# Will this change to a Trainium2 kernel pass its check?

The kernel runs 3 model parts in a row (glmedge, zamba, falcon3) on the 8 cores of one Trainium2 chip. It is written with Tile and Bass and kept as a source tree under src/, which a build step joins into one file. The check builds it, runs it in the instruction-level simulator with the race detector on, and compares the outputs with a reference. The source before the change passes.

## The change

~~~diff
--- a/src/common/partial.py
+++ b/src/common/partial.py
@@ -1,8 +1,8 @@
 from src.common import exchange, matmul
-def groups(k, n, b, banks, weights, features, sems):
+def groups(k, n, b, span, banks, weights, features, sems):
     pe, act, dve = sems
     message = k.t.m_part[:, n % 2]
-    for q in range(4):
+    for q in span:
         i = 4 * b + q
         ps, before = k.bank[banks[i % len(banks)]], i - len(banks)
         if before >= 0:
--- a/src/falcon3/qkv.py
+++ b/src/falcon3/qkv.py
@@ -18,7 +18,8 @@
 def project(k):
     t, s = k.t, k.s
     k.pe.wait_ge(s.x3_here, 16)
-    k.pe.wait_ge(s.fx_act, 5)
+    k.pe.wait_ge(s.kt_act, 8)
+    k.pe.wait_ge(s.kt_dve, 8)
     for i in range(2):
         k.pe.wait_ge(s.full[plan.Q[i]], plan.FULL_Q[i])
     k.pe.wait_ge(s.full[plan.WK], plan.FULL_WK)
--- a/src/falcon3/tokens.py
+++ b/src/falcon3/tokens.py
@@ -1,7 +1,7 @@
 from src.common import vectors
 from src.common.types import AF, F32, I32, OP
 def emit(k):
-    t, s, ps = k.t, k.s, k.bank[1]
+    t, s, ps = k.t, k.s, k.bank[5][:, 448:480]
     tok = t.x3[:, :, 0:64].rearrange("p m (i two) -> p m i two", two=2)[:, :, :, 1]
     gain = t.vec[:, vectors.FA:vectors.FA + 2].unsqueeze(2).to_broadcast([128, 2, 32])
     halves = lambda a: a.rearrange("p m (h i) -> p h m i", h=2)
@@ -12,9 +12,9 @@
     k.act.wait_ge(s.x3_dve, 2)
     k.act.activation(t.fsq[:], tok, AF.Square).then_inc(s.fx_act, 1)
     k.pe.wait_ge(s.fx_act, 1)
-    k.pe.wait_ge(s.kt_act, 8)
+    k.pe.wait_ge(s.x3_dve, 2)
     for m in range(2):
-        last = k.pe.matmul(ps[:, 0:32], t.ones[:], t.fsq[:, m, :], start=m == 0, stop=m == 1)
+        last = k.pe.matmul(ps, t.ones[:], t.fsq[:, m, :], start=m == 0, stop=m == 1)
     last.then_inc(s.fx_pe, 1)
     k.dve.wait_ge(s.fx_dve, 1)
     k.act.wait_ge(s.fx_pe, 1)
@@ -22,7 +22,7 @@
     for d in range(4):
         to = t.m_x3[:, 2 * d:2 * d + 2, :]
         k.dve.tensor_copy(to[:, :, 0:32].rearrange("p h (m i) -> p h m i", m=2), halves(t.sx[:])).then_inc(s.fx_dve, 1)
-        k.act.copy(to[:, :, 32:64].bitcast(F32), ps[:, 0:32].rearrange("p (h i) -> p h i", h=2)).then_inc(s.fx_act, 1)
+        k.act.copy(to[:, :, 32:64].bitcast(F32), ps.rearrange("p (h i) -> p h i", h=2)).then_inc(s.fx_act, 1)
         k.pool.tensor_copy(to[:, :, 64:96].rearrange("p h (m i) -> p h m i", m=2), halves(tok)).then_inc(s.fx_pool, 1)
     k.pool.wait_ge(s.fx_dve, 5)
     k.pool.wait_ge(s.fx_act, 5)
--- a/src/glmedge/down.py
+++ b/src/glmedge/down.py
@@ -1,18 +1,19 @@
 from src.common import exchange, norm, outputs, partial, stream, vectors
 from src.common.types import AF, OP
 from src.glmedge import plan
-def project(k, b):
+def project(k, b, span):
     t, s = k.t, k.s
-    if b == 0:
+    if (b, span[0]) == (0, 0):
         for i in range(3):
             k.pe.wait_ge(s.full[plan.WD[i]], plan.FULL_WD[i])
         k.pe.wait_ge(s.ffn_dve, 21)
     weights = lambda j: stream.view(k, plan.WD[j // 2], 2, 2048)[:, j % 2, :]
     features = [t.hid[:, j, b * 128:(b + 1) * 128] for j in range(6)]
-    partial.groups(k, b, b, (0, 1, 2, 3), weights, features, (s.down_pe, s.down_act, s.down_dve))
-    k.pool.wait_ge(s.down_act, 2 * b + 2)
-    k.pool.wait_ge(s.down_dve, 2 * b + 2)
-    exchange.send(k, exchange.PART, b, t.m_part[:, b % 2, :, 0:256], s.part_sent[b % 2])
+    partial.groups(k, b, b, span, (0, 1, 2, 3), weights, features, (s.down_pe, s.down_act, s.down_dve))
+    if span[-1] == 3:
+        k.pool.wait_ge(s.down_act, 2 * b + 2)
+        k.pool.wait_ge(s.down_dve, 2 * b + 2)
+        exchange.send(k, exchange.PART, b, t.m_part[:, b % 2, :, 0:256], s.part_sent[b % 2])
 def add(k, b):
     t, s, cols, ps = k.t, k.s, slice(b * 128, (b + 1) * 128), k.bank[6 + b % 2]
     k.pe.wait_ge(s.recv[exchange.PART][b], 16)
@@ -39,7 +40,8 @@
     k.pool.wait_ge(s.x2_dve, 3 * b + 3)
     exchange.send(k, exchange.X2, b, k.t.m_x2[:, b, :], s.sent)
 def store(k, b):
-    k.pe.wait_ge(k.s.bc_act, 7 + b)
+    k.pe.wait_ge(k.s.bc_act, (7, 7, 9)[b])
+    k.pe.wait_ge(k.s.out_act, b)
     k.pe.wait_ge(k.s.x2_dve, 3 * b + 1)
     outputs.turn(k, 0, b, k.t.x2, k.bank[5][:])
     outputs.send(k, 0, b)
--- a/src/schedule.py
+++ b/src/schedule.py
@@ -9,6 +9,7 @@
 from src.zamba import loads as zloads
 from src.zamba import oproj as zoproj
 from src.zamba import prep as zprep
+FRONT, REAR = (0, 1), (2, 3)
 def start(k):
     vectors.gain(k)
     for b in range(3):
@@ -16,7 +17,7 @@
     vectors.angles(k)
     stream.emit(k, loads.first(k))
     vectors.load(k)
-    stream.emit(k, loads.rest(k) + zloads.loads(k) + floads.loads(k) + zloads.last(k) + floads.last(k))
+    stream.emit(k, loads.rest(k) + zloads.early(k) + zloads.gate(k) + floads.loads(k) + floads.last(k))
     k.act.preload_act_table_set(norm.TABLE)
     consts.emit(k)
     prep.gain(k)
@@ -75,32 +76,36 @@
         ffn.project(k, j)
         ffn.activate(k, j)
     zprep.emit(k)
-    for b in range(3):
-        down.project(k, b)
-        if b > 0:
-            down.add(k, b - 1)
-            if b > 1:
-                down.hand_over(k, 0)
+    down.project(k, 0, FRONT + REAR)
+    down.project(k, 1, FRONT + REAR)
+    down.add(k, 0)
+    down.project(k, 2, FRONT)
+    down.hand_over(k, 0)
+    down.project(k, 2, REAR)
+    down.add(k, 1)
 def zamba_front(k):
     project.statistics(k, 0)
-    project.project(k, 0)
+    project.project(k, 0, 0)
+    down.hand_over(k, 1)
+    project.project(k, 0, 1)
     dt.project(k, 0)
     down.add(k, 2)
     down.tell(k)
     project.spread(k, 0)
     project.scale(k, 0)
-    down.hand_over(k, 1)
-    down.store(k, 0)
     project.statistics(k, 1)
+    project.project(k, 1, 0)
     down.hand_over(k, 2)
-    project.project(k, 1)
+    for b in range(2):
+        down.store(k, b)
+    project.project(k, 1, 1)
     dt.project(k, 1)
     project.spread(k, 1)
     project.scale(k, 1)
-    down.store(k, 1)
     zprep.factors(k)
     project.statistics(k, 2)
-    project.project(k, 2)
+    project.project(k, 2, 0)
+    project.project(k, 2, 1)
     dt.project(k, 2)
     dt.softplus(k)
     project.spread(k, 2)
@@ -112,72 +117,73 @@
     dt.turn(k)
     for i in range(4, 6):
         conv.convolve(k, i)
-    project.gate(k, 0, 0)
-    project.gate(k, 0, 1)
     link.products(k)
-def zamba_back(k):
+    for part in range(2):
+        project.gate(k, 0, part)
     for r in range(3):
         link.values(k, r)
+def zamba_back(k):
+    turn = lambda *which: [keys.turn(k, i) for i in which]
     for g in range(2):
         scan.fade(k, 0, g, 0)
-        keys.turn(k, g)
     project.gate_silu(k, 0)
     project.gate(k, 1, 0)
     scan.mix(k, 0, 0)
     scan.mix(k, 0, 1)
     gate.emit(k, 0)
-    for b in range(3):
-        outputs.arrived(k, 0, b)
     scan.fade(k, 1, 0, 0)
     scan.fade(k, 1, 0, 1)
-    keys.turn(k, 2)
+    turn(0, 1)
+    zoproj.project(k, 0, FRONT)
+    gate.sums(k, 0)
+    zoproj.project(k, 0, REAR)
+    for b in range(3):
+        outputs.arrived(k, 0, b)
+    scan.fade(k, 1, 1, 0)
+    turn(2)
+    scan.fade(k, 1, 1, 1)
+    turn(3)
     project.gate(k, 1, 1)
-    scan.fade(k, 1, 1, 0)
-    keys.turn(k, 3)
-    gate.sums(k, 0)
-    zoproj.project(k, 0)
-    scan.fade(k, 1, 1, 1)
     project.gate_silu(k, 1)
-    project.gate(k, 2, 0)
     scan.mix(k, 1, 0)
     scan.mix(k, 1, 1)
     gate.emit(k, 1)
-    keys.turn(k, 4)
-    keys.turn(k, 5)
+    for part in range(2):
+        project.gate(k, 2, part)
+    project.gate_silu(k, 2)
+    zoproj.add(k, 0)
+    turn(4, 5)
+    tokens.emit(k)
     for r in range(3):
         scan.fade(k, 2, 0, r)
-        keys.turn(k, 6 + r)
-    project.gate(k, 2, 1)
+        turn(6 + r)
+    zoproj.project(k, 1, FRONT)
     gate.sums(k, 1)
-    zoproj.project(k, 1)
-    project.gate_silu(k, 2)
-    for b in range(9, 13):
-        keys.turn(k, b)
-    zoproj.add(k, 0)
+    zoproj.project(k, 1, REAR)
+    zoproj.store(k, 0)
+    turn(9, 10, 11, 12)
     scan.mix(k, 2, 0)
-    for b in range(13, 16):
-        keys.turn(k, b)
-    tokens.emit(k)
-    zoproj.store(k, 0)
+    turn(13, 14, 15)
+    fqkv.statistics(k)
+    fqkv.project(k)
+    fqkv.rotate(k)
     for r in range(3):
         scan.fade(k, 2, 1, r)
     scan.mix(k, 2, 1)
     gate.emit(k, 2)
-    fqkv.statistics(k)
-    fqkv.project(k)
-    fqkv.rotate(k)
-    gate.sums(k, 2)
-    zoproj.project(k, 2)
     attend.scores(k)
     attend.softmax(k)
     zoproj.add(k, 1)
+    zoproj.project(k, 2, FRONT)
+    gate.sums(k, 2)
+    attend.turn(k)
+    zoproj.project(k, 2, REAR)
+    attend.mix(k)
+    foproj.project(k)
     zoproj.store(k, 1)
-    attend.turn(k)
-    attend.mix(k)
-    zoproj.add(k, 2)
-    foproj.project(k)
     for b in range(2):
         outputs.arrived(k, 1, b)
+    zoproj.add(k, 2)
     zoproj.store(k, 2)
     final.emit(k)
 def run(tc, ins, outs):
--- a/src/zamba/gate.py
+++ b/src/zamba/gate.py
@@ -30,6 +30,10 @@
     if b == 0:
         k.pe.wait_ge(s.bc_act, 9)
         k.pe.wait_ge(s.out_act, 3)
+    else:
+        k.pe.wait_ge(s.bc_act, 9 + b)
+        k.pe.wait_ge(s.x3_dve, 2 * b - 1)
+        k.pe.wait_ge(s.fx_act, 5)
     norm.partial(k, k.t.gq[:], ps)
     k.dve.wait_ge(s.ss_pe, 7 + b)
     k.dve.wait_ge(s.part_sent[(3 + b) % 2], 16 * ((3 + b) // 2))
--- a/src/zamba/loads.py
+++ b/src/zamba/loads.py
@@ -1,22 +1,23 @@
 import concourse.bass as bass
 from src.common import exchange, stream
 from src.zamba import plan
-def loads(k):
+def _halves(k, slots, of, free):
+    out = []
+    for i, slot in enumerate(slots):
+        to = stream.view(k, slot, 8, 512)
+        out.append((slot, free[i], [(to[:, a:a + 4, :], of[:, 8 * i + a:8 * i + a + 4, :]) for a in (0, 4)]))
+    return out
+def early(k):
     s = k.s
     u, pair = k.ins["zamba_w_u"].rearrange("(k p) c -> p k c", p=128), k.pid // 2
     to = stream.view(k, plan.PG, 16, 128)
     out = [(plan.PG, (s.oproj_pe, 3), [(to[:, :, 64 * i:64 * i + 64], u[:, :, bass.ds(pair * 64 + c, 64)]) for i, c in enumerate((4096, 4352))])]
-    wide = ((plan.V, u[:, :, bass.ds(k.pid * 512, 512)], ((s.qkv_pe, 3), (s.ffn_pe, 3))),
-            (plan.Z, k.ins["zamba_w_z"].rearrange("(k p) c -> p k c", p=128), ((s.recv[exchange.X2][2], 16), None)))
-    for slots, of, free in wide:
-        for i, slot in enumerate(slots):
-            to = stream.view(k, slot, 8, 512)
-            out.append((slot, free[i], [(to[:, a:a + 4, :], of[:, 8 * i + a:8 * i + a + 4, :]) for a in (0, 4)]))
-    return out
-def last(k):
-    of, out = k.ins["zamba_w_o"].rearrange("(j p) c -> p j c", p=128), []
+    out += _halves(k, plan.V, u[:, :, bass.ds(k.pid * 512, 512)], ((s.qkv_pe, 3), (s.ffn_pe, 3)))
+    of = k.ins["zamba_w_o"].rearrange("(j p) c -> p j c", p=128)
     for i, slot in enumerate(plan.O):
         to = stream.view(k, slot, 2, 2048)
-        out.append((slot, None, [(to[:, j], of[:, 2 * i + j]) for j in range(2)]))
+        out.append((slot, (s.ffn_pe, (7, 11)[i]), [(to[:, j], of[:, 2 * i + j]) for j in range(2)]))
     return out
+def gate(k):
+    return _halves(k, plan.Z, k.ins["zamba_w_z"].rearrange("(k p) c -> p k c", p=128), ((k.s.recv[exchange.X2][2], 16), None))
 
--- a/src/zamba/oproj.py
+++ b/src/zamba/oproj.py
@@ -1,15 +1,17 @@
 from src.common import exchange, norm, outputs, partial, stream
 from src.common.types import OP
 from src.zamba import plan
-def project(k, b):
+def project(k, b, span):
     t, s = k.t, k.s
-    if b == 0:
+    if (b, span[0]) == (0, 0):
         for slot in plan.O:
             k.pe.wait_ge(s.full[slot], plan.FULL)
         k.pe.wait_ge(s.lk_act, 3)
     k.pe.wait_ge(s.gt_dve, 4 * b + 4)
     weights = lambda j: stream.view(k, plan.O[j // 2], 2, 2048)[:, j % 2, :]
-    partial.groups(k, 3 + b, b, (6, 7), weights, [t.mg[:, b % 2, j, :] for j in range(4)], (s.zo_pe, s.zo_act, s.zo_dve))
+    partial.groups(k, 3 + b, b, span, (6, 7), weights, [t.mg[:, b % 2, j, :] for j in range(4)], (s.zo_pe, s.zo_act, s.zo_dve))
+    if span[-1] < 3:
+        return
     if b == 0:
         k.pool.wait_ge(s.credit[1], 16)
     k.pool.wait_ge(s.zo_act, 2 * b + 2)
@@ -22,7 +24,7 @@
     k.act.preload_act_table_set(norm.TABLE)
     norm.gathered(k, 9 + b, exchange.sums(k, exchange.ZPART, b), 4096, t.eps5)
     k.pe.wait_ge(s.recv[exchange.ZPART][b], 16)
-    k.pe.wait_ge(s.ss_dve, min(8 + b, 9))
+    k.pe.wait_ge(s.ss_dve, 7 + b)
     k.pe.wait_ge(s.out_act, 3 + b)
     partial.add(k, exchange.ZPART, b, ps[:, 0:256]).then_inc(s.za_pe, 1)
     norm.spread(k, 9 + b, 5, 27 + 3 * b, first=256)
@@ -33,6 +35,7 @@
     k.dve.tensor_tensor(out=t.x3[:, :, cols], in0=t.zy[:], in1=t.x2[:, :, cols], op=OP.add).then_inc(s.x3_dve, 1)
 def store(k, b):
     k.pe.wait_ge(k.s.x3_dve, 2 * b + 2)
+    k.pe.wait_ge(k.s.ss_dve, min(8 + b, 9))
     outputs.turn(k, 1, b, k.t.x3, k.bank[5][:])
     outputs.send(k, 1, b)
 
--- a/src/zamba/project.py
+++ b/src/zamba/project.py
@@ -5,27 +5,29 @@
     return stream.view(k, slots[c // 8], 8, 512)[:, c % 8, cols]
 def _x(k, c, b):
     return exchange.place(k, exchange.X2, b)[:, c // 2, c % 2 * 128:c % 2 * 128 + 128]
-def project(k, b):
+def project(k, b, part):
     s = k.s
-    if b == 0:
-        for slot in (plan.PG, *plan.V):
-            k.pe.wait_ge(s.full[slot], plan.FULL)
-        k.pe.wait_ge(s.down_act, 6)
-        k.pe.wait_ge(s.down_dve, 6)
-    elif b == 2:
-        k.pe.wait_ge(s.zu_dve, 2)
-    k.pe.wait_ge(s.recv[exchange.X2][b], 16)
-    for j in range(4):
+    if part == 0:
+        if b == 0:
+            for slot in (plan.PG, *plan.V):
+                k.pe.wait_ge(s.full[slot], plan.FULL)
+            k.pe.wait_ge(s.down_act, 6)
+            k.pe.wait_ge(s.down_dve, 6)
+        elif b == 2:
+            k.pe.wait_ge(s.zu_dve, 2)
+        k.pe.wait_ge(s.recv[exchange.X2][b], 16)
+    for j in (2 * part, 2 * part + 1):
         matmul.run(k, k.bank[b % 2][:, j * 128:(j + 1) * 128], [(_weights(k, plan.V, c, slice(j * 128, j * 128 + 128)), _x(k, c, b)) for c in range(16)])
-    w = stream.view(k, plan.PG, 16, 128)
-    matmul.run(k, k.bank[2 + b % 2][:, 0:128], [(w[:, c, :], _x(k, c, b)) for c in range(16)]).then_inc(s.zp_pe, 1)
+    if part:
+        w = stream.view(k, plan.PG, 16, 128)
+        matmul.run(k, k.bank[2 + b % 2][:, 0:128], [(w[:, c, :], _x(k, c, b)) for c in range(16)]).then_inc(s.zp_pe, 1)
 def statistics(k, b):
     k.act.wait_ge(k.s.recv[exchange.X2][b], 16)
     k.act.preload_act_table_set(norm.TABLE)
     norm.gathered(k, 6 + b, exchange.sums(k, exchange.X2, b), 2048, k.t.eps5)
 def spread(k, b):
     if b > 0:
-        k.pe.wait_ge(k.s.out_act, b)
+        k.pe.wait_ge(k.s.out_act, 2)
     norm.spread(k, 6 + b, 5, 18 + 3 * b)
 def scale(k, b):
     t, s, cols = k.t, k.s, slice(4 + b * 128, 132 + b * 128)
~~~

## Review

The diff changes the order of calls in zamba_front, where down.store and project.spread share bank 5 by the printed arguments. Which calls stand in src/schedule.py before the change, and in which order do the Zamba parts run?

~~~text
$ cat -n src/schedule.py | sed -n '60,139p'
60	        oproj.residual(k, b)
61	        if b > 0:
62	            oproj.hand_over(k, b - 1)
63	    oproj.hand_over(k, 2)
64	    oproj.tell(k)
65	    ffn.statistics(k, 0)
66	    ffn.project_block(k, 0)
67	    ffn.spread(k, 0)
68	    ffn.activate_block(k, 0)
69	    for b in (1, 2):
70	        ffn.statistics(k, b)
71	        ffn.project_block(k, b)
72	        ffn.spread(k, b)
73	        ffn.activate_block(k, b)
74	    for j in range(2, 6):
75	        ffn.project(k, j)
76	        ffn.activate(k, j)
77	    zprep.emit(k)
78	    for b in range(3):
79	        down.project(k, b)
80	        if b > 0:
81	            down.add(k, b - 1)
82	            if b > 1:
83	                down.hand_over(k, 0)
84	def zamba_front(k):
85	    project.statistics(k, 0)
86	    project.project(k, 0)
87	    dt.project(k, 0)
88	    down.add(k, 2)
89	    down.tell(k)
90	    project.spread(k, 0)
91	    project.scale(k, 0)
92	    down.hand_over(k, 1)
93	    down.store(k, 0)
94	    project.statistics(k, 1)
95	    down.hand_over(k, 2)
96	    project.project(k, 1)
97	    dt.project(k, 1)
98	    project.spread(k, 1)
99	    project.scale(k, 1)
100	    down.store(k, 1)
101	    zprep.factors(k)
102	    project.statistics(k, 2)
103	    project.project(k, 2)
104	    dt.project(k, 2)
105	    dt.softplus(k)
106	    project.spread(k, 2)
107	    project.scale(k, 2)
108	    down.store(k, 2)
109	    dt.run(k)
110	    for i in range(4):
111	        conv.convolve(k, i)
112	    dt.turn(k)
113	    for i in range(4, 6):
114	        conv.convolve(k, i)
115	    project.gate(k, 0, 0)
116	    project.gate(k, 0, 1)
117	    link.products(k)
118	def zamba_back(k):
119	    for r in range(3):
120	        link.values(k, r)
121	    for g in range(2):
122	        scan.fade(k, 0, g, 0)
123	        keys.turn(k, g)
124	    project.gate_silu(k, 0)
125	    project.gate(k, 1, 0)
126	    scan.mix(k, 0, 0)
127	    scan.mix(k, 0, 1)
128	    gate.emit(k, 0)
129	    for b in range(3):
130	        outputs.arrived(k, 0, b)
131	    scan.fade(k, 1, 0, 0)
132	    scan.fade(k, 1, 0, 1)
133	    keys.turn(k, 2)
134	    project.gate(k, 1, 1)
135	    scan.fade(k, 1, 1, 0)
136	    keys.turn(k, 3)
137	    gate.sums(k, 0)
138	    zoproj.project(k, 0)
139	    scan.fade(k, 1, 1, 1)
~~~

Lines 85-111 show spread(0), then store(0), spread(1), store(1); the changed order runs stores 0 and 1 before spread(1), and down.hand_over(1) moves between the halves of project(0). What do norm.spread and norm.gathered, called in the diff's project.py hunk, wait for and increment in src/common/norm.py?

~~~text
$ cat -n src/common/norm.py | sed -n '1,70p'
1	from src.common.types import AF, F32
2	TABLE = "natural_log_exp_and_others"
3	PLAN = [
4	    ("ss", "state", 13824, [128, 12], F32), ("rs", "state", 13888, [128, 12], F32), ("eight", "state", 13952, [128, 8], F32),
5	    ("bc", "state", 9216, [128, 6, 128], F32),
6	]
7	def gathered(k, n, parts, width, eps):
8	    k.act.wait_ge(k.s.norm_act, 3 * n - 3)
9	    k.act.activation(k.t.eight[:], parts, AF.Copy, accum_out=k.t.ss[:, n:n + 1]).then_inc(k.s.norm_act, 1)
10	    root(k, slice(n, n + 1), width, eps, 3 * n - 2)
11	def root(k, cols, width, eps, before):
12	    t, s = k.t, k.s
13	    k.act.wait_ge(s.norm_act, before)
14	    k.act.activation(t.rs[:, cols], t.ss[:, cols], AF.Ln, bias=eps[:], scale=1.0 / width).then_inc(s.norm_act, 1)
15	    k.act.wait_ge(s.norm_act, before + 1)
16	    k.act.activation(t.rs[:, cols], t.rs[:, cols], AF.Exp, scale=-0.5).then_inc(s.norm_act, 1)
17	def spread(k, n, bank, ready, count=1, first=0):
18	    t, s, ps = k.t, k.s, k.bank[bank][:, first:first + 128 * count]
19	    k.pe.wait_ge(s.norm_act, ready)
20	    k.pe.wait_ge(s.bc_act, n)
21	    for i in range(count):
22	        last = k.pe.matmul(ps[:, i * 128:(i + 1) * 128], t.rs[:, n + i:n + i + 1].to_broadcast([128, 128]), t.identf[:], start=True, stop=True)
23	    last.then_inc(s.norm_pe, count)
24	    k.act.wait_ge(s.norm_pe, n + count)
25	    k.act.copy(t.bc[:, n % 6:n % 6 + count, :], ps.rearrange("p (i t) -> p i t", i=count)).then_inc(s.bc_act, count)
26	def partial(k, squares, out, last=True):
27	    blocks = squares.shape[1]
28	    for m in range(blocks):
29	        ins = k.pe.matmul(out, squares[:, m, :], k.t.ones[:, 0:1], start=m == 0, stop=m == blocks - 1)
30	    if last:
31	        ins.then_inc(k.s.ss_pe, 1)
32	def attach(k, count, ps, message):
33	    k.dve.wait_ge(k.s.ss_pe, count)
34	    k.dve.tensor_copy(message.bitcast(F32), ps).then_inc(k.s.ss_dve, 1)
~~~

norm.spread waits at lines 19-20 for norm_act and bc_act, writes the bank columns at 22 and frees them by bc_act at 25; norm.gathered itself waits only for norm_act. How do down.add, down.hand_over and down.store in src/glmedge/down.py use these counts, x2_dve and the PSUM banks?

~~~text
$ cat -n src/glmedge/down.py | sed -n '1,60p'
1	from src.common import exchange, norm, outputs, partial, stream, vectors
2	from src.common.types import AF, OP
3	from src.glmedge import plan
4	def project(k, b):
5	    t, s = k.t, k.s
6	    if b == 0:
7	        for i in range(3):
8	            k.pe.wait_ge(s.full[plan.WD[i]], plan.FULL_WD[i])
9	        k.pe.wait_ge(s.ffn_dve, 21)
10	    weights = lambda j: stream.view(k, plan.WD[j // 2], 2, 2048)[:, j % 2, :]
11	    features = [t.hid[:, j, b * 128:(b + 1) * 128] for j in range(6)]
12	    partial.groups(k, b, b, (0, 1, 2, 3), weights, features, (s.down_pe, s.down_act, s.down_dve))
13	    k.pool.wait_ge(s.down_act, 2 * b + 2)
14	    k.pool.wait_ge(s.down_dve, 2 * b + 2)
15	    exchange.send(k, exchange.PART, b, t.m_part[:, b % 2, :, 0:256], s.part_sent[b % 2])
16	def add(k, b):
17	    t, s, cols, ps = k.t, k.s, slice(b * 128, (b + 1) * 128), k.bank[6 + b % 2]
18	    k.pe.wait_ge(s.recv[exchange.PART][b], 16)
19	    k.pe.wait_ge(s.ffn_dve, 17)
20	    if b == 2:
21	        k.pe.wait_ge(s.ss_dve, 4)
22	    partial.add(k, exchange.PART, b, ps[:, 0:256]).then_inc(s.add_pe, 1)
23	    k.dve.wait_ge(s.add_pe, b + 1)
24	    k.dve.tensor_tensor(out=t.x2[:, :, cols], in0=ps[:, 0:256].rearrange("p (m t) -> p m t", m=2), in1=t.x1[:, :, cols], op=OP.add).then_inc(s.x2_dve, 1)
25	    k.dve.wait_ge(s.x2_dve, 3 * b + 1)
26	    for m in range(2):
27	        k.dve.tensor_scalar(out=t.m_x2[:, b, m * 128:(m + 1) * 128], in0=t.x2[:, m, cols], scalar1=t.vec[:, vectors.ZA + m:vectors.ZA + m + 1], scalar2=None, op0=OP.mult).then_inc(s.x2_dve, 1)
28	    k.act.wait_ge(s.x2_dve, 3 * b + 1)
29	    k.act.wait_ge(s.ss_pe, (2, 3, 4)[b])
30	    k.act.activation(t.sq[:, b % 2], t.x2[:, :, cols], AF.Square).then_inc(s.x2_act, 1)
31	def hand_over(k, b):
32	    s, ps = k.s, k.bank[6 + b % 2]
33	    k.pe.wait_ge(s.x2_act, b + 1)
34	    norm.partial(k, k.t.sq[:, b % 2], ps[:, 256:257])
35	    norm.attach(k, 4 + b, ps[:, 256:257], k.t.m_x2[:, b, 256:])
36	    if b == 0:
37	        k.pool.wait_ge(s.credit[0], 16)
38	    k.pool.wait_ge(s.ss_dve, 4 + b)
39	    k.pool.wait_ge(s.x2_dve, 3 * b + 3)
40	    exchange.send(k, exchange.X2, b, k.t.m_x2[:, b, :], s.sent)
41	def store(k, b):
42	    k.pe.wait_ge(k.s.bc_act, 7 + b)
43	    k.pe.wait_ge(k.s.x2_dve, 3 * b + 1)
44	    outputs.turn(k, 0, b, k.t.x2, k.bank[5][:])
45	    outputs.send(k, 0, b)
46	def tell(k):
47	    k.pool.wait_ge(k.s.add_pe, 3)
48	    exchange.tell(k, 1, exchange.PART)
~~~

The diff stores through k.bank[5] and moves tokens.emit to k.bank[5] columns 448 to 480. Which lines of src name a PSUM bank, an outputs.turn, or the counters out_act and bc_act?

~~~text
$ grep -rnE 'k\.bank\[|outputs\.turn|out_act|bc_act|norm\.spread' src
src/schedule.py:30:    norm.spread(k, 0, 5, 6, 3)
src/common/norm.py:18:    t, s, ps = k.t, k.s, k.bank[bank][:, first:first + 128 * count]
src/common/norm.py:20:    k.pe.wait_ge(s.bc_act, n)
src/common/norm.py:25:    k.act.copy(t.bc[:, n % 6:n % 6 + count, :], ps.rearrange("p (i t) -> p i t", i=count)).then_inc(s.bc_act, count)
src/common/partial.py:7:        ps, before = k.bank[banks[i % len(banks)]], i - len(banks)
src/common/outputs.py:13:    k.act.copy(k.t.nat[:, b, :], half[:, 0:256]).then_inc(k.s.out_act, 1)
src/common/outputs.py:15:    k.pool.wait_ge(k.s.out_act, 3 * i + b + 1)
src/common/sems.py:5:    prep_pe prep_dve tab_dve tab_pe tab_act own_act own_pool stat_act norm_act norm_pe bc_act
src/common/sems.py:14:    out_pe out_act y_sent yo_done sent told
src/zamba/link.py:5:    places = [k.bank[6][:, 0:384], k.bank[7][:, 0:256], k.bank[7][:, 256:384]]
src/zamba/link.py:12:    t, s, half = k.t, k.s, k.bank[1 + r][:].bitcast(BF16)
src/zamba/project.py:19:        matmul.run(k, k.bank[b % 2][:, j * 128:(j + 1) * 128], [(_weights(k, plan.V, c, slice(j * 128, j * 128 + 128)), _x(k, c, b)) for c in range(16)])
src/zamba/project.py:21:    matmul.run(k, k.bank[2 + b % 2][:, 0:128], [(w[:, c, :], _x(k, c, b)) for c in range(16)]).then_inc(s.zp_pe, 1)
src/zamba/project.py:28:        k.pe.wait_ge(k.s.out_act, b)
src/zamba/project.py:29:    norm.spread(k, 6 + b, 5, 18 + 3 * b)
src/zamba/project.py:33:    k.dve.wait_ge(s.bc_act, 7 + b)
src/zamba/project.py:35:    k.dve.tensor_tensor(out=t.u[:, 0:4, cols], in0=k.bank[b % 2][:].rearrange("p (j t) -> p j t", j=4), in1=t.bc[:, b, :].unsqueeze(1).to_broadcast([128, 4, 128]), op=OP.mult).then_inc(s.zu_dve, 1)
src/zamba/project.py:36:    k.dve.tensor_tensor(out=t.u[:, 4, cols], in0=k.bank[2 + b % 2][:, 0:128], in1=t.bc[:, b, :], op=OP.mult).then_inc(s.zu_dve, 1)
src/zamba/project.py:47:        last = matmul.run(k, k.bank[0][:, j * 128:(j + 1) * 128], [(_weights(k, plan.Z, c, slice(j * 128, j * 128 + 128)), _x(k, c, b)) for c in range(16)])
src/zamba/project.py:55:    k.dve.tensor_tensor(out=t.zs[:].rearrange("p (j t) -> p j t", j=4), in0=k.bank[0][:].rearrange("p (j t) -> p j t", j=4),
src/zamba/dt.py:9:    matmul.run(k, k.bank[4][:, 8 * b:8 * b + 8], pairs).then_inc(s.dt_pe, 1)
src/zamba/dt.py:15:        k.dve.scalar_tensor_tensor(out=t.dx[:, b, :], in0=k.bank[4][:, 8 * b:8 * b + 8], scalar=t.rs[:, 6 + b:7 + b], in1=t.heads[:, 0, :], op0=OP.mult, op1=OP.add).then_inc(s.dt_dve, 1)
src/zamba/dt.py:29:    t, s, ps = k.t, k.s, k.bank[4]
src/zamba/dt.py:47:    t, s, half = k.t, k.s, k.bank[4][:].bitcast(BF16)
src/zamba/gate.py:13:    k.dve.tensor_tensor(out=t.ga[:], in0=k.bank[4][:], in1=t.skipv[:], op=OP.add).then_inc(s.gt_dve, 1)
src/zamba/gate.py:28:    s, ps = k.s, k.bank[5][:, 384 + b:385 + b]
src/zamba/gate.py:31:        k.pe.wait_ge(s.bc_act, 9)
src/zamba/gate.py:32:        k.pe.wait_ge(s.out_act, 3)
src/zamba/conv.py:8:        ps = k.bank[6 + i][0:64, 0:384]
src/zamba/conv.py:11:        ps = k.bank[i - 2][:, 0:384]
src/zamba/scan.py:10:    ps, cols, row = k.bank[2 + q % 2], slice(b * 128, b * 128 + 128), slice(r * 128, r * 128 + 128)
src/zamba/scan.py:45:        out = k.bank[4][64 * (h % 2):64 * (h % 2) + 64, h // 2 * 128:h // 2 * 128 + 128]
src/zamba/oproj.py:20:    t, s, cols, ps = k.t, k.s, slice(b * 128, (b + 1) * 128), k.bank[5]
src/zamba/oproj.py:26:    k.pe.wait_ge(s.out_act, 3 + b)
src/zamba/oproj.py:28:    norm.spread(k, 9 + b, 5, 27 + 3 * b, first=256)
src/zamba/oproj.py:29:    k.dve.wait_ge(s.bc_act, 10 + b)
src/zamba/oproj.py:36:    outputs.turn(k, 1, b, k.t.x3, k.bank[5][:])
src/glmedge/down.py:17:    t, s, cols, ps = k.t, k.s, slice(b * 128, (b + 1) * 128), k.bank[6 + b % 2]
src/glmedge/down.py:32:    s, ps = k.s, k.bank[6 + b % 2]
src/glmedge/down.py:42:    k.pe.wait_ge(k.s.bc_act, 7 + b)
(71 lines in all)
~~~

down.py shows store(b) waiting for bc_act 7+b, and bank 5 serves norm.spread, gate.sums, zoproj.add and the stores; 31 of the 71 matches were cut off. Open hazards: bank 5 overwrites, banks shared by keys and fqkv, early loads into plan.O, split groups, queue cycles. When does zamba's oproj free bank 5?

~~~text
$ cat -n src/zamba/oproj.py | sed -n '1,40p'
1	from src.common import exchange, norm, outputs, partial, stream
2	from src.common.types import OP
3	from src.zamba import plan
4	def project(k, b):
5	    t, s = k.t, k.s
6	    if b == 0:
7	        for slot in plan.O:
8	            k.pe.wait_ge(s.full[slot], plan.FULL)
9	        k.pe.wait_ge(s.lk_act, 3)
10	    k.pe.wait_ge(s.gt_dve, 4 * b + 4)
11	    weights = lambda j: stream.view(k, plan.O[j // 2], 2, 2048)[:, j % 2, :]
12	    partial.groups(k, 3 + b, b, (6, 7), weights, [t.mg[:, b % 2, j, :] for j in range(4)], (s.zo_pe, s.zo_act, s.zo_dve))
13	    if b == 0:
14	        k.pool.wait_ge(s.credit[1], 16)
15	    k.pool.wait_ge(s.zo_act, 2 * b + 2)
16	    k.pool.wait_ge(s.zo_dve, 2 * b + 2)
17	    k.pool.wait_ge(s.ss_dve, 7 + b)
18	    exchange.send(k, exchange.ZPART, b, t.m_part[:, (3 + b) % 2], s.part_sent[(3 + b) % 2])
19	def add(k, b):
20	    t, s, cols, ps = k.t, k.s, slice(b * 128, (b + 1) * 128), k.bank[5]
21	    k.act.wait_ge(s.recv[exchange.ZPART][b], 16)
22	    k.act.preload_act_table_set(norm.TABLE)
23	    norm.gathered(k, 9 + b, exchange.sums(k, exchange.ZPART, b), 4096, t.eps5)
24	    k.pe.wait_ge(s.recv[exchange.ZPART][b], 16)
25	    k.pe.wait_ge(s.ss_dve, min(8 + b, 9))
26	    k.pe.wait_ge(s.out_act, 3 + b)
27	    partial.add(k, exchange.ZPART, b, ps[:, 0:256]).then_inc(s.za_pe, 1)
28	    norm.spread(k, 9 + b, 5, 27 + 3 * b, first=256)
29	    k.dve.wait_ge(s.bc_act, 10 + b)
30	    k.dve.wait_ge(s.x3_dve, 2 * b)
31	    k.dve.tensor_tensor(out=t.zy[:], in0=ps[:, 0:256].rearrange("p (m t) -> p m t", m=2), in1=t.bc[:, 3 + b, :].unsqueeze(1).to_broadcast([128, 2, 128]), op=OP.mult).then_inc(s.x3_dve, 1)
32	    k.dve.wait_ge(s.x3_dve, 2 * b + 1)
33	    k.dve.tensor_tensor(out=t.x3[:, :, cols], in0=t.zy[:], in1=t.x2[:, :, cols], op=OP.add).then_inc(s.x3_dve, 1)
34	def store(k, b):
35	    k.pe.wait_ge(k.s.x3_dve, 2 * b + 2)
36	    outputs.turn(k, 1, b, k.t.x3, k.bank[5][:])
37	    outputs.send(k, 1, b)
~~~

Lines 24-28 and 35-36 with the diff show PE waiting for ss_dve and out_act in add, and for x3_dve and ss_dve in store, before it writes bank 5. What does src/falcon3/keys.py wait for and which banks does it write?

~~~text
$ grep -rnE '^def |bank|wait_ge|partial\.|exchange\.send|then_inc' src/falcon3/keys.py
4:def turn(k, b):
6:    half = k.bank[1][:].bitcast(BF16)
8:        k.pe.wait_ge(s.vd_dve, 1)
10:        k.pe.wait_ge(s.full[plan.K[i]], plan.FULL_K[i])
12:        k.pe.wait_ge((s.kt_act, s.kt_dve)[b % 2], (b + 1) // 2)
17:    last.then_inc(s.kt_pe, 1)
20:        k.dve.wait_ge(s.kt_pe, b + 1)
21:        k.dve.tensor_copy(out, of).then_inc(s.kt_dve, 1)
23:        k.act.wait_ge(s.kt_pe, b + 1)
24:        k.act.copy(out, of).then_inc(s.kt_act, 1)
~~~

keys.py line 6 uses bank 1 alone, line 12 makes a later turn wait for the previous turn's copy, and lines 21 and 24 raise kt_dve and kt_act. Does src/falcon3/qkv.py, whose wait the diff replaces, still cover the banks and the x3 data it reads?

~~~text
$ cat -n src/falcon3/qkv.py | sed -n '1,60p'
1	from src.common import matmul, norm, stream, vectors
2	from src.common.types import AF, AX, F32, OP
3	from src.falcon3 import plan
4	BLOCKS = (("q", 0), ("q", 256), ("k", 0), ("q", 128), ("q", 384), ("k", 128), ("v", 0), ("v", 128))
5	def statistics(k):
6	    t, s = k.t, k.s
7	    k.dve.wait_ge(s.x3_here, 16)
8	    k.dve.tensor_reduce(out=t.fss[:], in_=t.xr[:, :, 32:64].bitcast(F32).rearrange("p r i -> p i r"), axis=AX.X, op=OP.add).then_inc(s.fx_dve, 1)
9	    k.act.wait_ge(s.fx_dve, 6)
10	    k.act.preload_act_table_set(norm.TABLE)
11	    k.act.activation(t.frs[:], t.fss[:], AF.Ln, bias=t.eps6[:], scale=1.0 / 2048).then_inc(s.fx_act, 1)
12	    k.act.wait_ge(s.fx_act, 6)
13	    k.act.activation(t.frs[:], t.frs[:], AF.Exp, scale=-0.5).then_inc(s.fx_act, 1)
14	def _weights(k, name, c0, c):
15	    if name == "q":
16	        return stream.view(k, plan.Q[c // 8], 8, 512)[:, c % 8, c0:c0 + 128]
17	    return stream.view(k, plan.WK if name == "k" else plan.WV, 16, 256)[:, c, c0:c0 + 128]
18	def project(k):
19	    t, s = k.t, k.s
20	    k.pe.wait_ge(s.x3_here, 16)
21	    k.pe.wait_ge(s.fx_act, 5)
22	    for i in range(2):
23	        k.pe.wait_ge(s.full[plan.Q[i]], plan.FULL_Q[i])
24	    k.pe.wait_ge(s.full[plan.WK], plan.FULL_WK)
25	    k.pe.wait_ge(s.full[plan.WV], plan.FULL_WV)
26	    for i, (name, c0) in enumerate(BLOCKS):
27	        pairs = [(_weights(k, name, c0, c), t.xr[:, c // 2, c % 2 * 16:c % 2 * 16 + 16]) for c in range(16)]
28	        last = matmul.run(k, k.bank[1][:, 16 * i:16 * i + 16], pairs)
29	    last.then_inc(s.fx_pe, 1)
30	def rotate(k):
31	    t, s = k.t, k.s
32	    cos, sin = (t.vec[:, c:c + 1] for c in (vectors.COS, vectors.SIN))
33	    step = lambda i: i.then_inc(s.fx_dve, 1)
34	    k.dve.wait_ge(s.fx_pe, 2)
35	    k.dve.wait_ge(s.fx_act, 7)
36	    step(k.dve.tensor_tensor(out=t.fa[:], in0=k.bank[1][:, 0:128].rearrange("p (n i) -> p n i", n=8), in1=t.frs[:].unsqueeze(1).to_broadcast([128, 8, 16]), op=OP.mult))
37	    k.dve.wait_ge(s.fx_dve, 7)
38	    lo, hi = t.fa[:, 0:3, :], t.fa[:, 3:6, :]
39	    step(k.dve.tensor_scalar(out=t.ft[:, 0], in0=hi, scalar1=sin, scalar2=None, op0=OP.mult))
40	    step(k.dve.tensor_scalar(out=t.ft[:, 1], in0=lo, scalar1=sin, scalar2=None, op0=OP.mult))
41	    k.dve.wait_ge(s.fx_dve, 9)
42	    k.dve.wait_ge(s.kt_act, 8)
43	    for c, (x, op) in enumerate(((lo, OP.subtract), (hi, OP.add))):
44	        q = t.qm[:, c, :].rearrange("p (b s) -> p s b", s=34)[:, 0:2, :]
45	        step(k.dve.scalar_tensor_tensor(out=q, in0=x[:, 0:2, :], scalar=cos, in1=t.ft[:, c, 0:2, :], op0=OP.mult, op1=op))
46	        step(k.dve.scalar_tensor_tensor(out=t.kT[:, :, c, 256], in0=x[:, 2, :], scalar=cos, in1=t.ft[:, c, 2, :], op0=OP.mult, op1=op))
~~~

Line 28 writes bank 1 and the new kt_act 8 and kt_dve 8 waits answer for it, since keys.turn copies it; x3_here stays. The diff also moves tokens ahead of scan.fade(2, 0, r) and fqkv ahead of scan.fade(2, 1, r), and loads plan.O early. Which tile offsets and slots do the plans in src give?

~~~text
$ grep -rnE '^ +\("[a-z0-9_]+", "|^[A-Z][A-Z_0-9, ]* = ' src
src/main.py:2:ALL = ("core_a", "core_b", "hbm")
src/main.py:3:QUAD = ("core_a", "core_b")
src/common/norm.py:2:TABLE = "natural_log_exp_and_others"
src/common/norm.py:3:PLAN = [
src/common/norm.py:4:    ("ss", "state", 13824, [128, 12], F32), ("rs", "state", 13888, [128, 12], F32), ("eight", "state", 13952, [128, 8], F32),
src/common/norm.py:5:    ("bc", "state", 9216, [128, 6, 128], F32),
src/common/outputs.py:2:PLAN = [("nat", "state", 12288, [128, 3, 256], BF16)]
src/common/arena.py:7:FIRST, END = 16512, 229344
src/common/arena.py:8:CONST = FIRST
src/common/arena.py:9:STATE = CONST + 7168
src/common/arena.py:10:MESSAGE = STATE + 14080
src/common/arena.py:11:GATHER = MESSAGE + 17536
src/common/arena.py:12:WEIGHTS = GATHER + exchange.BYTES
src/common/arena.py:13:KEYS = WEIGHTS + stream.LATE * stream.SLOT_BYTES
src/common/arena.py:14:SCRATCH = KEYS + 18720
src/common/arena.py:15:REGIONS = {
src/common/stream.py:3:SLOTS, SLOT_BYTES, LATE = 12, 8192, 11
src/common/stream.py:4:PLAN = [
src/common/stream.py:5:    ("weights", "weights", 0, [128, LATE, SLOT_BYTES // 2], BF16),
src/common/stream.py:6:    ("late", "gather", exchange.SPARE, [128, SLOT_BYTES // 2], BF16),
src/common/consts.py:2:PLAN = [
src/common/consts.py:3:    ("ident", "const", 0, [128, 128], BF16), ("identf", "const", 256, [128, 128], F32), ("tri", "const", 768, [128, 128], F32),
src/common/consts.py:4:    ("onesf", "const", 1280, [128, 128], F32), ("ones", "const", 1792, [128, 128], BF16), ("mask", "const", 2048, [128, 128], BF16),
src/common/consts.py:6:    ("eps6", "const", 6112, [128, 1], F32), ("eps5", "const", 6144, [128, 1], F32),
src/common/consts.py:8:IDENT, PERM, TRI, MASKS, PICK, QM = 10, 12, 3, 5, 9, 10
src/common/util.py:5:F32, BF16 = mybir.dt.float32, mybir.dt.bfloat16
src/common/util.py:6:OP, AF, AX = mybir.AluOpType, mybir.ActivationFunctionType, mybir.AxisListType
src/common/util.py:7:GROUPS = [list(range(8))]
src/common/vectors.py:3:PLAN = [
src/common/vectors.py:4:    ("rows", "const", 4864, [32, 128], BF16), ("vec", "const", 5120, [128, 32], F32), ("heads", "const", 5248, [128, 3, 8], BF16),
src/common/vectors.py:5:    ("gain", "const", 5312, [128, 16], BF16), ("gainf", "const", 5344, [128, 16], F32), ("wdt", "const", 5408, [128, 16, 8], BF16),
src/common/vectors.py:6:    ("cosn", "const", 5664, [128, 3, 32], BF16), ("sinn", "const", 5856, [128, 3, 32], BF16), ("xown", "state", 12288, [128, 3, 256], BF16),
src/common/vectors.py:8:GM, ZA, GO, FA, COS, SIN, TAPS = 0, 2, 4, 8, 10, 11, 12
src/common/vectors.py:9:SMALL = 16 * 17
src/common/exchange.py:2:MIX, X1, PART, X2, ZPART = range(5)
src/common/exchange.py:3:KIND = ("mix", "x1", "part", "x2", "zpart")
src/common/exchange.py:4:TO_EACH = (False, False, True, False, True)
src/common/exchange.py:5:WIDTH = (256, 258, 258, 258, 258)
src/common/exchange.py:6:BYTES = 3 * 3 * 8 * 258 * 2
src/common/exchange.py:7:SPARE = 12384
(99 lines in all)
~~~

Those lines give the regions and 8192-byte slots, but 59 matches were cut off, including the Zamba and Falcon plans. Which scratch, message or key tiles and which slot constants W, V, Z, O, PG, K and Q does src define?

~~~text
$ grep -rnE '^ +\("(sq|hid|m_part|gq|mg|zs|ga|sx|fsq|fss|frs|xr|fa|ft|qm|m_x3|zy|x3|x2|kT|pr|sc|u|vd|lk|w|f|s|g|m|a)[a-z0-9_]*", "(scratch|message|keys|gather|state)"|^(\(?)(WD|PG|V|Z|O|K|Q|WK|WV|WO|G|U|FULL)[A-Z_, ]* = ' src
src/main.py:3:QUAD = ("core_a", "core_b")
src/common/norm.py:4:    ("ss", "state", 13824, [128, 12], F32), ("rs", "state", 13888, [128, 12], F32), ("eight", "state", 13952, [128, 8], F32),
src/common/arena.py:11:GATHER = MESSAGE + 17536
src/common/arena.py:13:KEYS = WEIGHTS + stream.LATE * stream.SLOT_BYTES
src/common/util.py:6:OP, AF, AX = mybir.AluOpType, mybir.ActivationFunctionType, mybir.AxisListType
src/common/util.py:7:GROUPS = [list(range(8))]
src/common/vectors.py:8:GM, ZA, GO, FA, COS, SIN, TAPS = 0, 2, 4, 8, 10, 11, 12
src/common/exchange.py:3:KIND = ("mix", "x1", "part", "x2", "zpart")
src/common/exchange.py:10:    ("g_mix", "gather", 0, [128, 3, 8, 256], BF16), ("g_x2", "gather", 0, [128, 3, 8, 258], BF16),
src/common/exchange.py:11:    ("g_x1", "gather", 12384, [128, 3, 8, 258], BF16), ("g_part", "gather", 24768, [128, 3, 8, 258], BF16),
src/common/exchange.py:12:    ("m_mix", "message", 0, [128, 3, 256], BF16), ("m_x1", "message", 1536, [128, 3, 258], BF16),
src/common/exchange.py:13:    ("m_x2", "message", 3104, [128, 3, 258], BF16), ("m_part", "message", 4672, [128, 2, 8, 258], BF16),
src/common/types.py:3:OP, AF, AX = mybir.AluOpType, mybir.ActivationFunctionType, mybir.AxisListType
src/common/types.py:4:GROUPS = [list(range(8))]
src/zamba/plan.py:4:    ("skipv", "scratch", 4096, [128, 512], BF16),
src/zamba/plan.py:5:    ("u", "scratch", 5120, [128, 5, 388], BF16), ("pz", "scratch", 5120, [128, 4, 512], BF16),
src/zamba/plan.py:7:    ("vd", "scratch", 16128, [128, 3, 512], BF16), ("ez", "scratch", 19200, [128, 2, 512], BF16),
src/zamba/plan.py:8:    ("ga", "state", 0, [128, 512], BF16), ("gg", "state", 1024, [128, 512], BF16), ("gq", "state", 2048, [128, 4, 128], BF16),
src/zamba/plan.py:9:    ("zy", "state", 3072, [128, 2, 128], F32), ("nrun", "state", 4096, [128, 384], BF16), ("th", "state", 4864, [128, 512], BF16),
src/zamba/plan.py:12:    ("split", "state", 6464, [128, 2, 3, 24], BF16), ("ea", "state", 6752, [128, 8], F32), ("skip", "state", 6784, [128, 4], BF16),
src/zamba/plan.py:13:    ("go", "state", 6816, [128, 4], BF16), ("run", "state", 6848, [128, 384], BF16),
src/zamba/plan.py:14:    ("mg", "message", 0, [128, 2, 4, 128], BF16),
src/zamba/plan.py:15:    ("x3", "message", 12928, [128, 2, 384], BF16),
src/zamba/plan.py:17:PG, V, Z, O = 2, (1, 3), (4, 5), (6, 7)
src/zamba/plan.py:18:FULL = 64
src/glmedge/plan.py:6:    ("x2", "state", 7680, [128, 2, 384], BF16), ("hid", "message", 12928, [128, 6, 384], BF16),
src/glmedge/plan.py:12:    ("gs", "scratch", 0, [128, 2, 384], F32), ("us", "scratch", 3072, [128, 2, 384], F32), ("silu", "scratch", 6144, [128, 2, 384], F32),
src/glmedge/plan.py:13:    ("sq", "scratch", 11776, [128, 2, 2, 128], BF16),
src/glmedge/plan.py:15:WKV, WQ, WO, WGU, WD = 0, 1, 2, 3, (9, 10, 0)
src/glmedge/plan.py:16:FULL_WD = (32, 32, 64)
src/falcon3/plan.py:5:    ("kT", "keys", 0, [128, 16, 2, 258], BF16), ("qm", "keys", 16512, [128, 2, 544], BF16), ("yo", "keys", 0, [32, 2048], BF16),
src/falcon3/plan.py:6:    ("m_x3", "message", 16000, [128, 8, 96], BF16), ("xr", "message", 14464, [128, 8, 96], BF16),
src/falcon3/plan.py:14:K, V, Q, WK, WV, O = (8, 9), (3, 2), (10, 0), 11, 1, (8, 9)
src/falcon3/plan.py:15:FULL_K, FULL_V, FULL_Q, FULL_WK, FULL_WV, FULL_O = (64, 64), (96, 96), (64, 96), 32, 96, (96, 96)
~~~

The plans put Zamba's O in slots 6 and 7 and keep x3, m_x3 and xr apart at 12928, 16000 and 14464; fss, frs, fsq and fa were not shown. The loads now free slots 6 and 7 by ffn_pe 7 and 11. Which glmedge lines read those slots and raise ffn_pe?

~~~text
$ grep -rnE 'ffn_pe|stream\.view|WGU|slot|for j in|for i in|project_block|^def |^    return' src/glmedge
src/glmedge/down.py:4:def project(k, b):
src/glmedge/down.py:7:        for i in range(3):
src/glmedge/down.py:10:    weights = lambda j: stream.view(k, plan.WD[j // 2], 2, 2048)[:, j % 2, :]
src/glmedge/down.py:11:    features = [t.hid[:, j, b * 128:(b + 1) * 128] for j in range(6)]
src/glmedge/down.py:16:def add(k, b):
src/glmedge/down.py:31:def hand_over(k, b):
src/glmedge/down.py:41:def store(k, b):
src/glmedge/down.py:46:def tell(k):
src/glmedge/layer.py:3:def run(env):
src/glmedge/layer.py:9:    return x2
src/glmedge/layer.py:10:def attention(env, keep):
src/glmedge/layer.py:60:        for i in range(3):
src/glmedge/layer.py:104:    return mixA, xo, gm, wo
src/glmedge/layer.py:105:def ffn(env, keep, mixA, xo, gm, wo, x2):
src/glmedge/layer.py:129:        for j in range(6):
src/glmedge/plan.py:15:WKV, WQ, WO, WGU, WD = 0, 1, 2, 3, (9, 10, 0)
src/glmedge/attention.py:4:def scores(k, b):
src/glmedge/attention.py:16:def softmax(k, b):
src/glmedge/attention.py:32:def transpose(k, b):
src/glmedge/attention.py:43:def mix(k, b):
src/glmedge/ffn.py:6:def _x(k, c, b):
src/glmedge/ffn.py:7:    return exchange.place(k, exchange.X1, b)[:, c // 2, c % 2 * 128:c % 2 * 128 + 128]
src/glmedge/ffn.py:8:def statistics(k, b):
src/glmedge/ffn.py:12:def spread(k, b):
src/glmedge/ffn.py:15:def project_block(k, b):
src/glmedge/ffn.py:18:        k.pe.wait_ge(s.full[plan.WGU], 32)
src/glmedge/ffn.py:19:        k.pe.wait_ge(s.full[plan.WGU + 1], 32)
src/glmedge/ffn.py:23:        w = stream.view(k, plan.WGU + up, 16, 256)
src/glmedge/ffn.py:24:        for j in range(2):
src/glmedge/ffn.py:27:    last.then_inc(s.ffn_pe, 1)
src/glmedge/ffn.py:28:def project(k, j):
src/glmedge/ffn.py:38:            k.pe.wait_ge(s.full[plan.WGU + j + up], 32)
src/glmedge/ffn.py:39:        w, ps = stream.view(k, plan.WGU + j // 2 * 2 + up, 16, 256)[:, :, j % 2 * 128:j % 2 * 128 + 128], k.bank[BANKS[j][up]]
src/glmedge/ffn.py:42:        last.then_inc(s.ffn_pe, 1)
src/glmedge/ffn.py:43:def _finish(k, step, silu, gs, us, out):
src/glmedge/ffn.py:49:def activate_block(k, b):
src/glmedge/ffn.py:54:    k.dve.wait_ge(s.ffn_pe, b + 1)
src/glmedge/ffn.py:58:def activate(k, j):
src/glmedge/ffn.py:62:        k.dve.wait_ge(s.ffn_pe, 2 * j + up)
src/glmedge/loads.py:3:def _w(k, name):
(78 lines in all)
~~~

WGU 3 and ffn.py lines 38-42 put slot 6 last under ffn_pe 7 (j 3, up 1) and slot 7 under 10 (j 5, up 0), so the waits 7 and 11 cover O. Where do the Falcon and Zamba scratch tiles lie, and by what does src/common/partial.py count?

~~~text
$ grep -rnE '^ +\("[a-zA-Z_0-9]+", "(scratch|keys)"|"f(ss|rs|sq|a|t)", |"(sx|qm|nrun|run)", |message = k.t|if q ==|before >=|wait_ge\(.*(before|part_sent)|^def groups|\(pe, |act if|message\[' src
src/common/norm.py:13:    k.act.wait_ge(s.norm_act, before)
src/common/norm.py:15:    k.act.wait_ge(s.norm_act, before + 1)
src/common/partial.py:2:def groups(k, n, b, banks, weights, features, sems):
src/common/partial.py:4:    message = k.t.m_part[:, n % 2]
src/common/partial.py:8:        if before >= 0:
src/common/partial.py:9:            k.pe.wait_ge(act if before % 2 == 0 else dve, before // 2 + 1)
src/common/partial.py:13:        last.then_inc(pe, 1)
src/common/partial.py:14:        out, of = message[:, 2 * q:2 * q + 2, 0:256], ps[:].rearrange("p (s c) -> p s c", s=2)
src/common/partial.py:15:        engine = k.act if q % 2 == 0 else k.dve
src/common/partial.py:16:        engine.wait_ge(pe, i + 1)
src/common/partial.py:18:            engine.wait_ge(k.s.part_sent[n % 2], 16 * (n // 2))
src/zamba/layer.py:122:                            nc.tensor.matmul(ps[:, (t - r) * 128:(t - r + 1) * 128], dta[:, q, h:h + 1].to_broadcast([128, 128]), env.tri[:] if q == t else env.onesf[:], start=q == 0, stop=q == t and t > r)
src/zamba/gate.py:35:    k.dve.wait_ge(s.part_sent[(3 + b) % 2], 16 * ((3 + b) // 2))
src/zamba/plan.py:3:    ("diag", "scratch", 0, [128, 5, 4, 128], BF16), ("zs", "scratch", 0, [128, 512], F32), ("sz", "scratch", 2048, [128, 2, 512], BF16),
src/zamba/plan.py:4:    ("skipv", "scratch", 4096, [128, 512], BF16),
src/zamba/plan.py:5:    ("u", "scratch", 5120, [128, 5, 388], BF16), ("pz", "scratch", 5120, [128, 4, 512], BF16),
src/zamba/plan.py:6:    ("uT", "scratch", 9216, [128, 4, 384], BF16), ("pg", "scratch", 12288, [64, 2, 384], BF16), ("link", "scratch", 13824, [128, 3, 384], BF16),
src/zamba/plan.py:7:    ("vd", "scratch", 16128, [128, 3, 512], BF16), ("ez", "scratch", 19200, [128, 2, 512], BF16),
src/zamba/plan.py:9:    ("zy", "state", 3072, [128, 2, 128], F32), ("nrun", "state", 4096, [128, 384], BF16), ("th", "state", 4864, [128, 512], BF16),
src/zamba/plan.py:13:    ("go", "state", 6816, [128, 4], BF16), ("run", "state", 6848, [128, 384], BF16),
src/zamba/scan.py:11:    if q == 0:
src/glmedge/plan.py:7:    ("p", "keys", 0, [128, 6, 384], BF16), ("pT", "keys", 4608, [128, 2, 3, 384], BF16), ("junk", "keys", 9216, [128, 2048], BF16),
src/glmedge/plan.py:8:    ("cosd", "keys", 13312, [128, 3, 128], BF16), ("sind", "keys", 14080, [128, 3, 128], BF16), ("stat", "keys", 14848, [128, 4, 6], F32),
src/glmedge/plan.py:9:    ("cosT", "scratch", 0, [128, 384], F32), ("sinT", "scratch", 1536, [128, 384], F32), ("raw", "scratch", 3072, [128, 2, 3, 128], BF16),
src/glmedge/plan.py:10:    ("ra", "scratch", 5632, [128, 3, 128], F32), ("rb", "scratch", 7168, [128, 3, 128], F32), ("rot", "scratch", 8704, [128, 3, 384], BF16),
src/glmedge/plan.py:11:    ("v", "scratch", 11008, [128, 3, 128], BF16),
src/glmedge/plan.py:12:    ("gs", "scratch", 0, [128, 2, 384], F32), ("us", "scratch", 3072, [128, 2, 384], F32), ("silu", "scratch", 6144, [128, 2, 384], F32),
src/glmedge/plan.py:13:    ("sq", "scratch", 11776, [128, 2, 2, 128], BF16),
src/falcon3/layer.py:5:    with tc.tile_pool(name="fa", bufs=1) as pool, tc.tile_pool(name="fw", bufs=2) as wk:
src/falcon3/plan.py:5:    ("kT", "keys", 0, [128, 16, 2, 258], BF16), ("qm", "keys", 16512, [128, 2, 544], BF16), ("yo", "keys", 0, [32, 2048], BF16),
src/falcon3/plan.py:8:    ("sx", "weights", S5, [128, 2, 32], BF16), ("fsq", "weights", S5 + 128, [128, 2, 32], BF16), ("fss", "weights", S5 + 256, [128, 16], F32),
src/falcon3/plan.py:9:    ("frs", "weights", S5 + 320, [128, 16], F32), ("fa", "weights", S5 + 384, [128, 8, 16], F32), ("ft", "weights", S5 + 896, [128, 2, 3, 16], F32),
~~~

partial.py lines 8-9 and 16 count by i, so a split alters no count, while sx, fsq, fss, frs, fa and ft lie in the weights at S5. attend.scores and softmax now precede zoproj.project(2), which reads slots 6 and 7 and writes banks 6 and 7. Which offsets, banks and waits do the Falcon lines use?

~~~text
$ grep -rnE 'k\.bank\[|, S[0-9]|S[0-9]+.* = |k\.pe\.wait_ge\(s\.[a-eg-z]|k\.pe\.wait_ge\(s\.fx|zo_|gt_|"weights"|^def (scores|softmax|mix|turn|project)' src/falcon3
src/falcon3/tokens.py:4:    t, s, ps = k.t, k.s, k.bank[1]
src/falcon3/tokens.py:14:    k.pe.wait_ge(s.fx_act, 1)
src/falcon3/tokens.py:15:    k.pe.wait_ge(s.kt_act, 8)
src/falcon3/final.py:12:    k.pe.wait_ge(s.fx_dve, 25)
src/falcon3/final.py:13:    k.pe.wait_ge(s.z_dve, 6)
src/falcon3/final.py:16:        ps = k.bank[bank]
src/falcon3/plan.py:3:S5, S4 = 5 * 8192, 4 * 8192
src/falcon3/plan.py:7:    ("fin", "weights", S4, [128, 8, 256], F32),
src/falcon3/plan.py:8:    ("sx", "weights", S5, [128, 2, 32], BF16), ("fsq", "weights", S5 + 128, [128, 2, 32], BF16), ("fss", "weights", S5 + 256, [128, 16], F32),
src/falcon3/plan.py:9:    ("frs", "weights", S5 + 320, [128, 16], F32), ("fa", "weights", S5 + 384, [128, 8, 16], F32), ("ft", "weights", S5 + 896, [128, 2, 3, 16], F32),
src/falcon3/plan.py:10:    ("fp", "weights", S5 + 1280, [32, 258], BF16), ("fpT", "weights", S5 + 1824, [128, 2, 32], BF16), ("fpb", "weights", S5 + 1952, [128, 32], F32),
src/falcon3/plan.py:11:    ("fnew", "weights", S5 + 2080, [128, 2, 16, 2], F32), ("fmT", "weights", S5 + 2336, [128, 2, 16, 2], BF16), ("fstat", "weights", S5 + 2464, [32, 4], F32),
src/falcon3/plan.py:12:    ("part", "weights", S5 + 2496, [128, 256], F32), ("fsum", "keys", 4096, [128, 2, 512], F32), ("fy", "keys", 8192, [128, 16, 2, 16], F32),
src/falcon3/attend.py:4:def scores(k):
src/falcon3/attend.py:6:    k.pe.wait_ge(s.const_pool, consts.QM)
src/falcon3/attend.py:7:    k.pe.wait_ge(s.kt_dve, 8)
src/falcon3/attend.py:8:    k.pe.wait_ge(s.fx_dve, 13)
src/falcon3/attend.py:11:            last = k.pe.matmul(k.bank[1][0:32, 0:257], t.qm[:, c, b * 32:b * 32 + 32], t.kT[:, b, c, 0:257], start=b + c == 0, stop=b == 15 and c == 1)
src/falcon3/attend.py:13:def softmax(k):
src/falcon3/attend.py:14:    t, s, ps, st = k.t, k.s, k.bank[1][0:32, 0:257], k.t.fstat
src/falcon3/attend.py:26:def turn(k):
src/falcon3/attend.py:28:    half, row = k.bank[1][:].bitcast(BF16), k.bank[1][:, 64:96]
src/falcon3/attend.py:29:    k.pe.wait_ge(s.fx_dve, 17)
src/falcon3/attend.py:40:def mix(k):
src/falcon3/attend.py:41:    t, s, ps = k.t, k.s, k.bank[1]
src/falcon3/attend.py:42:    k.pe.wait_ge(s.fx_dve, 19)
src/falcon3/qkv.py:18:def project(k):
src/falcon3/qkv.py:20:    k.pe.wait_ge(s.x3_here, 16)
src/falcon3/qkv.py:21:    k.pe.wait_ge(s.fx_act, 5)
src/falcon3/qkv.py:28:        last = matmul.run(k, k.bank[1][:, 16 * i:16 * i + 16], pairs)
src/falcon3/qkv.py:36:    step(k.dve.tensor_tensor(out=t.fa[:], in0=k.bank[1][:, 0:128].rearrange("p (n i) -> p n i", n=8), in1=t.frs[:].unsqueeze(1).to_broadcast([128, 8, 16]), op=OP.mult))
src/falcon3/oproj.py:4:def project(k):
src/falcon3/oproj.py:5:    t, s, ps = k.t, k.s, k.bank[1]
src/falcon3/oproj.py:6:    k.pe.wait_ge(s.fx_dve, 21)
src/falcon3/keys.py:4:def turn(k, b):
src/falcon3/keys.py:6:    half = k.bank[1][:].bitcast(BF16)
src/falcon3/keys.py:8:        k.pe.wait_ge(s.vd_dve, 1)
~~~

Falcon scratch lies in slots 4 and 5 and in keys, clear of O slots 6 and 7, and Falcon attention uses bank 1, not banks 6 and 7. The tail of the scan, the gate internals and the output helpers were not read in full. Does the check find a hazard in bank 5, the slots or the new order?

## Verdict

1. The change splits groups, reorders stores, tokens and Falcon work, and loads O early.
2. Bank 5, front: store(1) now precedes spread(1). bc_act 7 covers spread(0) (norm.py:25), out_act 1 covers store(0), and out_act 2 in spread(1) covers both stores. store(2) needs bc_act 9, which spread(2) gives.
3. Bank 5, back: sums(1) needs bc_act 10, x3_dve 1 and fx_act 5, so add(0) and the token copies are read; store(0) needs x3_dve 2 and ss_dve 8. add(1) takes ss_dve 8 and out_act 4; store(1), add(2) and store(2) need ss_dve 9.
4. Slots: WGU is 3. ffn.py:38-42 frees slot 6 at ffn_pe 7 and slot 7 at 10; the waits are 7 and 11.
5. sx and fsq lie in slot 5, which Z fills. tokens follows both gate parts of block 2, and x3_dve 2 comes after add(0), later on PE.
6. Bank 1: keys.turn is covered by kt_act 8 and kt_dve 8 before fqkv. attend uses bank 1, so project(2) in banks 6 and 7 is clear.
7. Groups: partial.py:8-9 and 16 count by i, so a split alters no count. hand_over(0) and hand_over(1) stay in ss_pe order.
8. Open: gate internals, Pool queue and output helpers were not read; a cycle there is unlikely. Weighed most is bank 5, and it holds.

Forecast: passes.

## The check

~~~text
tile_stack_glmedge_zamba_falcon3.py: 40 modules, 1517 lines
Relative error of output 0 in the simulator: 4.443e-03
Relative error of output 1 in the simulator: 6.683e-03
Relative error of output 2 in the simulator: 7.691e-03
1 passed
~~~

## What the pass rests on

The changed kernel passed with errors of 4.443e-03, 6.683e-03 and 7.691e-03. The wait in spread(1) for out_act 2 is the candidate, since store(1) precedes it; dt.project stands between them on PE. Does dt.project wait for something that would order store(1) before spread(1) anyway?

~~~text
$ cat -n src/zamba/dt.py | sed -n '1,20p'
1	from src.common import exchange, matmul
2	from src.common.types import AF, BF16, OP
3	def project(k, b):
4	    s = k.s
5	    if b == 0:
6	        k.pe.wait_ge(s.ffn_dve, 16)
7	    x = exchange.place(k, exchange.X2, b)
8	    pairs = [(x[:, c // 2, c % 2 * 128:c % 2 * 128 + 128], k.t.wdt[:, c, :]) for c in range(16)]
9	    matmul.run(k, k.bank[4][:, 8 * b:8 * b + 8], pairs).then_inc(s.dt_pe, 1)
10	def softplus(k):
11	    t, s = k.t, k.s
12	    k.dve.wait_ge(s.dt_pe, 3)
13	    k.dve.wait_ge(s.norm_act, 24)
14	    for b in range(3):
15	        k.dve.scalar_tensor_tensor(out=t.dx[:, b, :], in0=k.bank[4][:, 8 * b:8 * b + 8], scalar=t.rs[:, 6 + b:7 + b], in1=t.heads[:, 0, :], op0=OP.mult, op1=OP.add).then_inc(s.dt_dve, 1)
16	    k.act.wait_ge(s.dt_dve, 3)
17	    k.act.activation(t.dl[:], t.dx[:], AF.Abs).then_inc(s.dt_act, 1)
18	    k.act.wait_ge(s.dt_act, 1)
19	    k.act.activation(t.dl[:], t.dl[:], AF.Exp, scale=-1.0).then_inc(s.dt_act, 1)
20	    k.act.wait_ge(s.dt_act, 2)
~~~

down.store calls outputs.turn with bank 5. Which engine copies the turned block out of the bank, and from which columns?

~~~text
$ cat -n src/common/outputs.py | sed -n '1,26p'
1	from src.common.types import BF16, I32
2	PLAN = [("nat", "state", 12288, [128, 3, 256], BF16)]
3	def staging(k):
4	    return [[k.nc.dram_tensor(f"y{i}_{b}", [128, 2048], BF16, addr_space="Shared") for b in range(3)] for i in range(2)]
5	def turn(k, i, b, own, ps):
6	    half = ps.bitcast(BF16)
7	    for m in range(2):
8	        last = k.pe.transpose(half[:, m * 128:(m + 1) * 128], own[:, m, b * 128:(b + 1) * 128], k.t.ident[:])
9	    last.then_inc(k.s.out_pe, 1)
10	    k.act.wait_ge(k.s.out_pe, 3 * i + b + 1)
11	    if i == 1:
12	        k.act.wait_ge(k.s.y_sent, 48)
13	    k.act.copy(k.t.nat[:, b, :], half[:, 0:256]).then_inc(k.s.out_act, 1)
14	def send(k, i, b):
15	    k.pool.wait_ge(k.s.out_act, 3 * i + b + 1)
16	    k.pool.remote_dma_broadcast_einops(k.stage[i][b][:, :].bitcast(I32), k.t.nat[:, b, :].bitcast(I32), remote_sem=k.s.y_here[3 * i + b], local_sem=k.s.y_sent, repeat="R p c -> S p (R c)")
17	def arrived(k, i, b):
18	    k.pool.wait_ge(k.s.y_here[3 * i + b], 32)
19	    k.pool.engine_nop().then_inc(k.s.y_done[3 * i + b], 1)
20	def store(k):
21	    for i in range(2):
22	        for b in range(3):
23	            k.sp.dma_start(out=k.outs[i][b * 128:(b + 1) * 128, :], in_=k.stage[i][b][:, :])
24	    k.sp.dma_start(out=k.outs[2][:, :], in_=k.t.yo[:])
25	def done(k):
26	    s = k.s
~~~

dt.project(1) waits for nothing, and outputs.py line 13 copies bf16 columns 0 to 255 of bank 5 by ACT, which are the 512 bytes that spread(1) writes as 128 F32 columns. Does the check report the overwrite when spread(1) waits for store(0) alone, as before the change?

In the new order store(0) and store(1) both precede spread(1). The wait for out_act 2 holds PE until ACT has copied store(1) out of bank 5. With the old count b, spread(1) waits for out_act 1, which only answers for store(0). norm_act 21 comes from statistics(1), earlier on ACT than that copy, and dt.project(1) has no wait. PE should then write bank 5 at norm.py:22 while the ACT copy at outputs.py:13 reads it: a data race. spread(2) keeps its count of 2.

~~~diff
--- a/src/zamba/project.py
+++ b/src/zamba/project.py
@@ -27,7 +27,7 @@
     norm.gathered(k, 6 + b, exchange.sums(k, exchange.X2, b), 2048, k.t.eps5)
 def spread(k, b):
     if b > 0:
-        k.pe.wait_ge(k.s.out_act, 2)
+        k.pe.wait_ge(k.s.out_act, b)
     norm.spread(k, 6 + b, 5, 18 + 3 * b)
 def scale(k, b):
     t, s, cols = k.t, k.s, slice(4 + b * 128, 132 + b * 128)
~~~

The build likely succeeds, and the race detector should report a RaceCondition on PSUM bank 5 between the ACT copy at src/common/outputs.py:13 for store(1) and the PE matmul at src/common/norm.py:22 for spread(1).

~~~text
tile_stack_glmedge_zamba_falcon3.py: 40 modules, 1517 lines
E   concourse.bass_interp.WorkerRaceCondition: Worker process crashed during simulation: 1 (exit code 1), 2 (exit code 1), 3 (exit code 1), 4 (exit code 1), 5 (exit code 1), 6 (exit code 1), 7 (exit code 1), 8 (exit code 1)
E   Worker 1 raised bass_rust.PsumBankConflict: PSUM bank conflict (core 0): PE WRITE(bank5) and the earlier Activation READ(bank5) both use PSUM bank 5, partitions 0-31, and nothing orders them: the earlier instruction is Activation instruction #72 and engine PE is only synchronized with Activation instructions through #71. Two engines may not access one 2048-byte PSUM bank within the same 32-partition quadrant at the same time, reads included and whether or not their bytes overlap (here partitions 0-127 on Activation and 0-127 on PE): the bank is one single-ported RAM per partition and the hardware does not arbitrate. On trn2 the NEFF runs to completion and NRT reports TRAINIUM_NC_ERROR_TYPE_PSUM_COLLISION (NRT_EXEC_COMPLETED_WITH_ERR, code 1004), a colliding read can return corrupted data and a colliding Activation or DVE write is mostly dropped; measured for every pairing of a PE write, an Activation read or write and a DVE read or write in one block, clean across quadrants and across banks. Order the two with a semaphore wait, or put them on different banks. (neuron-cc's schedul
E   Prior Instruction I-2433 : ACT TensorCopy wait:S[out_pe]>=2 out=[dt.bfloat16@timed_kernel/nat_135_set+256:[[768, 128], [1, 256]]] in=[dt.bfloat16@bank5_set:[[1024, 128], [1, 256]]]  update:S[out_act]++1 layer=timed_kernel
E   Current Instruction I-2503 :  PE Matmult wait:S[bc_act]>=7 out=[dt.float32@bank5_set:[[512, 128], [1, 128]]] in=[dt.float32@timed_kernel/identf_102_set:[[128, 128], [1, 128]], dt.float32@timed_kernel/rs_122_set+7:[[12, 128], [0, 128]]] start_tensor_calc=True stop_tensor_calc=True tile_size=(128, 128) tile_position=(0, 0)  update:S[norm_pe]++1 layer=timed_kernel
E   Prior READ AP: PhysicalAccessPattern(ap=[[1024, 128], [1, 256]], offset=0, dtype=dt.bfloat16, dynamic_ap_info=None, memref='bank5', memsetref='bank5_set', shape_register=None, bass_ap=None)
E   Current WRITE AP: PhysicalAccessPattern(ap=[[512, 128], [1, 128]], offset=0, dtype=dt.float32, dynamic_ap_info=None, memref='bank5', memsetref='bank5_set', shape_register=None, bass_ap=None)
E   Prior Instruction Traceback:
E     File "test_sim_stack_glmedge_zamba_falcon3.py", line 1161, in test_tile_stack_glmedge_zamba_falcon3
E       _rtest()
E     File "test_sim_stack_glmedge_zamba_falcon3.py", line 867, in test_tile_stack_glmedge_zamba_falcon3
E       _ret = tile_stack_glmedge_zamba_falcon3_kernel(tc, ins, outs)
E     File "src/main.py:16, in tile_stack_glmedge_zamba_falcon3_kernel
E       schedule__run(tc, ins, outs)
E     File "src/schedule.py:196, in schedule__run
E       schedule__zamba_front(k)
E     File "src/schedule.py:100, in schedule__zamba_front
E       glmedge_down__store(k, b)
E     File "src/glmedge/down.py:46, in glmedge_down__store
E       common_outputs__turn(k, 0, b, k.t.x2, k.bank[5][:])
E     File "src/common/outputs.py:13, in common_outputs__turn
E       k.act.copy(k.t.nat[:, b, :], half[:, 0:256]).then_inc(k.s.out_act, 1)
E   Current Instruction Traceback:
E     File "test_sim_stack_glmedge_zamba_falcon3.py", line 1161, in test_tile_stack_glmedge_zamba_falcon3
E       _rtest()
E     File "test_sim_stack_glmedge_zamba_falcon3.py", line 867, in test_tile_stack_glmedge_zamba_falcon3
E       _ret = tile_stack_glmedge_zamba_falcon3_kernel(tc, ins, outs)
E     File "src/main.py:16, in tile_stack_glmedge_zamba_falcon3_kernel
E       schedule__run(tc, ins, outs)
E     File "src/schedule.py:196, in schedule__run
E       schedule__zamba_front(k)
E     File "src/schedule.py:103, in schedule__zamba_front
E       zamba_project__spread(k, 1)
E     File "src/zamba/project.py:31, in zamba_project__spread
E       common_norm__spread(k, 6 + b, 5, 18 + 3 * b)
E     File "src/common/norm.py:22, in common_norm__spread
E       last = k.pe.matmul(ps[:, i * 128:(i + 1) * 128], t.rs[:, n + i:n + i + 1].to_broadcast([128, 128]), t.identf[:], start=True, stop=True)
E   (The other workers' errors are in this exception's `raised`, and on stderr.)
1 failed
~~~

## Why

In the changed zamba_front, down.store(0) and down.store(1) both precede project.spread(1), and all three use PSUM bank 5. ACT copies each store out at src/common/outputs.py:13 and raises out_act; PE writes the spread at src/common/norm.py:22. The wait for out_act 2 in src/zamba/project.py orders the second copy before that write. With the count put back to b, the run failed between these two instructions. The runs do not isolate the other guards, such as the O slot waits or those in gate.sums.

The forecast for that run named the right pair but expected a RaceCondition; worker 1 raised PsumBankConflict.

In both passing versions the out_act count awaited in spread(1) equalled the number of stores issued ahead of it, and the changed order with one less failed.

Read before the verdict: src/schedule.py:60-139, src/common/norm.py:1-70, src/glmedge/down.py:1-60, src/zamba/oproj.py:1-40, src/falcon3/qkv.py:1-60.
